# Will this change to a Trainium2 kernel pass its check?

The kernel runs 3 model parts in a row (unet, mamba780, pythia1b) on the 8 cores of one Trainium2 chip. It is written with Tile and Bass and kept as a source tree under src/, which a build step joins into one file. The check builds it, runs it in the instruction-level simulator with the race detector on, and compares the outputs with a reference. The source before the change passes.

## The change

~~~diff
--- a/src/loads.py
+++ b/src/loads.py
@@ -42,7 +42,9 @@
 def project(k):
     return 7, by_chunk(k.s.wmo, k.i["mamba780_w_o"][:, :], 3) + by_chunk(k.s.pup, k.i["pythia1b_w_up"][:, :], 8)
 def tail(k):
-    return 2, by_chunk(k.s.pk, k.i["pythia1b_w_k"][:, :], 2) + by_chunk(k.s.pv, k.i["pythia1b_w_v"][:, :], 2)
+    return 2, by_chunk(k.s.pk, k.i["pythia1b_w_k"][:, :], 2)
+def tail_out(k):
+    return 4, by_chunk(k.s.pv, k.i["pythia1b_w_v"][:, :], 2)
 def norm(k):
     return 6, cache(k.s.val, k.i["pythia1b_v_past"]) + by_chunk(k.s.po, k.i["pythia1b_w_o"][:, :], 2) + by_chunk(k.s.pdown, k.i["pythia1b_w_down"][:, :], 8)
 
--- a/src/mamba/intake.py
+++ b/src/mamba/intake.py
@@ -16,7 +16,6 @@
     mine = bass.ds(k.pid * OUT, OUT)
     nc.sync.dma_start(out=s.xres24[:], in_=k.y0d[CUT:T, mine])
     nc.sync.dma_start(out=s.xres[:], in_=k.y0d[0:T, mine].rearrange("(a p) c -> p a c", p=128))
-    nc.sync.dma_start(out=k.o[0][:, :], in_=k.y0d[:, 0:1280])
 def repeat(k):
     for n in range(2):
         for a in range(5):
--- a/src/mamba/output.py
+++ b/src/mamba/output.py
@@ -1,13 +1,14 @@
-from src.common import exchange
+from src.common import exchange, stream
 from src.common.types import OP, X
 from src.mamba.config import EPS, OUT, TAIL
 INNER = 3072
-def tail(k):
+def tail(k, loads):
     nc, s = k.nc, k.s
     with exchange.opened(k, [s.mg24all[:], s.ss24all[:]], 2) as cc:
         exchange.gather(k, cc, [(s.mg24all[:], s.mg24[:].rearrange("p n t -> p (n t)"), "R p f -> S p R f", None), (s.ss24all[:], s.ss24[:], "R p f -> S (R p) f", None)])
     done = {(k.pe, 2): [s.mg24all[:], s.ss24all[:], s.onesf[:], s.wmo[:]], (k.dve, 2): [s.y1t[:], s.r24[:], s.xres24[:], *k.whole(6, 7)], (k.pool, 1): [s.r24[:], s.mhalf[:]]}
     with k.tc.tile_critical(name="mamba_tail_out", done=done):
+        stream.issue(k, done, loads, [(k.pe, 1)])
         for c in range(24):
             m = nc.tensor.matmul(k.bank(6, TAIL, OUT), lhsT=s.mg24all[:, c // 3, TAIL * (c % 3) : TAIL * (c % 3) + TAIL], rhs=s.wmo[:, c, :], start=c == 0, stop=c == 23)
         m.then_inc(k.pe, 1)
--- a/src/pythia/heads.py
+++ b/src/pythia/heads.py
@@ -13,27 +13,28 @@
         for n in tiles:
             for c in range(CHUNKS):
                 m = t.matmul(k.bank(7, 128, B, B * n), lhsT=s.pup[:, c, 128 * n : 128 * n + 128], rhs=s.hm[:, c, :], start=c == 0, stop=c == CHUNKS - 1)
-        m.then_inc(k.pe, 1)
+        return m
     for n in range(4):
+        m = columns(n)
+    m.then_inc(k.pe, 1)
+    for n in (4, 5):
         m = columns(n)
     m.then_inc(k.pe, 1)
     t.wait_ge(k.dve, 1)
     t.matmul(k.bank(5, 128, 2 * B).rearrange("p (n b) -> p n b", b=B), lhsT=s.pswap[:], rhs=s.qkv[:, 0:4:2, :], start=True, stop=True).then_inc(k.pe, 1)
-    for n in (4, 5):
-        m = columns(n)
-    m.then_inc(k.pe, 1)
-    hidden(range(0, 4))
+    hidden(range(0, 4)).then_inc(k.pe, 1)
     t.wait_ge(k.dve, 4)
     for b in range(B):
         for e in range(2):
             m = t.matmul(k.bank(5, 128, 1, b), lhsT=s.kt[:, e, b, :], rhs=s.qb[:, e, b : b + 1], start=e == 0, stop=e == 1)
     m.then_inc(k.pe, 1)
+    hidden(range(4, 6))
     t.wait_ge(k.dve, 6)
     for e in range(2):
         t.matmul(k.bank(6, B, 1, S), lhsT=s.prod[:, e, :], rhs=s.onesf[:, 0:1], start=e == 0, stop=e == 1)
     t.wait_ge(k.dve, 7)
     t.matmul(k.bank(6, B, S), lhsT=s.st[:], rhs=s.identf[:], start=True, stop=True).then_inc(k.pe, 1)
-    hidden(range(4, 8))
+    hidden(range(6, 8)).then_inc(k.pe, 1)
     t.wait_ge(k.dve, 10)
     t.matmul(k.bank(5, 128, B), lhsT=s.pp[:, 0:S], rhs=s.ident[0:B, 0:B], start=True, stop=True)
     t.wait_ge(k.dve, 11)
@@ -53,14 +54,14 @@
         v.tensor_tensor(dst, src, s.vp[:, b0 : b0 + n].unsqueeze(2).broadcast_to([128, n, B]), OP.add).then_inc(k.dve, 1)
     v.wait_ge(k.pe, 1)
     biased(s.qkv[:, 0:4, :], 6, 0, 4, bq)
-    v.wait_ge(k.pe, 2)
+    v.wait_ge(k.pe, 3)
     v.tensor_scalar(s.rtmp[:], k.bank(5, 128, 2 * B).rearrange("p (n b) -> p n b", b=B), sin, None, OP.mult).then_inc(k.dve, 1)
     v.wait_ge(k.dve, 2)
     v.scalar_tensor_tensor(turned, turned, cos, s.rtmp[:], OP.mult, OP.add).then_inc(k.dve, 1)
     v.wait_ge(k.dve, 3)
     v.tensor_scalar(s.qb[:], s.qkv[:, 0:2, :], SCALE, None, OP.mult).then_inc(k.dve, 1)
     v.scalar_tensor_tensor(s.prod[:], s.qkv[:, 0:2, :], SCALE, s.qkv[:, 2:4, :], OP.mult, OP.mult).then_inc(k.dve, 1)
-    v.wait_ge(k.pe, 3)
+    v.wait_ge(k.pe, 2)
     biased(s.qkv[:, 4:6, :], 6, 4, 2, bq + 4)
     v.wait_ge(k.pe, 5)
     v.tensor_copy(s.st[:], k.bank(5, 128, B)).then_inc(k.dve, 1)
--- a/src/pythia/intake.py
+++ b/src/pythia/intake.py
@@ -2,6 +2,7 @@
 from src.common import exchange, stream
 from src.common.types import OP
 from src.common.vectors import COLS
+from src.common.warm import busy
 from src.pythia.config import B, EPS
 def receive(k):
     s = k.s
@@ -12,7 +13,7 @@
     nc, s = k.nc, k.s
     v = nc.vector
     used = [s.yg[:], s.lst[:], s.lmv[:], s.pn[:], s.hwa[:], s.hwm[:], s.vp[:]]
-    done = {(k.pe, 1): [s.pn[:], s.ident[:]], (k.dve, 10): [s.ha[:]], (k.dve, 14): [s.hm[:], *used, *k.whole(5)], (k.pool, 1): [s.lmv[:], s.mhalf[:]]}
+    done = {(k.pe, 1): [s.pn[:], s.ident[:], s.ones[:], *k.whole(6)], (k.dve, 10): [s.ha[:]], (k.dve, 14): [s.hm[:], *used, *k.whole(5)], (k.pool, 1): [s.lmv[:], s.mhalf[:]]}
     with k.tc.tile_critical(name="pythia_norm", done=done):
         stream.issue(k, done, loads, [(k.dve, 1)])
         for c in range(3):
@@ -27,6 +28,7 @@
         nc.gpsimd.tensor_tensor(s.lmv[:, 3:4], s.lmv[:, 2:3], s.mhalf[0:B], OP.pow).then_inc(k.pool, 1)
         v.wait_ge(k.pool, 1)
         v.tensor_scalar(s.pn[:], s.yg[:, 0:1536], s.lmv[:, 0:1], s.lmv[:, 3:4], OP.subtract, OP.mult).then_inc(k.dve, 1)
+        busy(k, 16, 6)
         nc.tensor.wait_ge(k.dve, 7)
         for c in range(12):
             m = nc.tensor.matmul(k.bank(5, 128, B, B * c), lhsT=s.pn[:, 128 * c : 128 * c + 128], rhs=s.ident[0:B, 0:B], start=True, stop=True)
--- a/src/schedule.py
+++ b/src/schedule.py
@@ -35,7 +35,7 @@
     m_in.local_moves(k)
     m_tail.tail(k, loads.tail(k))
     gates.gate(k, 0)
-    m_out.tail(k)
+    m_out.tail(k, loads.tail_out(k))
     p_in.receive(k)
     cache.turn_keys(k, 6, 12, (6, 7))
     gates.gate(k, 1)
@@ -43,6 +43,7 @@
     gates.grams(k)
 def pythia(k):
     p_in.norm(k, loads.norm(k))
+    k.nc.sync.dma_start(out=k.o[0][:, :], in_=k.y0d[:, 0:1280])
     ssd.mix(k)
     heads.heads(k)
     p_in.residual(k)
~~~

## Review

The change moves the pv load into mamba_tail_out, the output copy into pythia, adds warm work on bank 6 in pythia_norm, and reorders counts in heads.py. How does src/pythia/heads.py set waits and counts before the change?

~~~text
$ cat -n src/pythia/heads.py | sed -n '1,80p'
1	from src.common.tables import ahead
2	from src.common.types import FN, OP, X
3	from src.common.vectors import COLS
4	from src.pythia.config import B, CHUNKS, S, SCALE, UP
5	def tensor_engine(k):
6	    s, t = k.s, k.nc.tensor
7	    def columns(n):
8	        w, e = (s.pq, s.pk, s.pv)[n // 2], n % 2
9	        for c in range(CHUNKS):
10	            m = t.matmul(k.bank(6, 128, B, B * n), lhsT=w[:, c, 128 * e : 128 * e + 128], rhs=s.ha[:, c, :], start=c == 0, stop=c == CHUNKS - 1)
11	        return m
12	    def hidden(tiles):
13	        for n in tiles:
14	            for c in range(CHUNKS):
15	                m = t.matmul(k.bank(7, 128, B, B * n), lhsT=s.pup[:, c, 128 * n : 128 * n + 128], rhs=s.hm[:, c, :], start=c == 0, stop=c == CHUNKS - 1)
16	        m.then_inc(k.pe, 1)
17	    for n in range(4):
18	        m = columns(n)
19	    m.then_inc(k.pe, 1)
20	    t.wait_ge(k.dve, 1)
21	    t.matmul(k.bank(5, 128, 2 * B).rearrange("p (n b) -> p n b", b=B), lhsT=s.pswap[:], rhs=s.qkv[:, 0:4:2, :], start=True, stop=True).then_inc(k.pe, 1)
22	    for n in (4, 5):
23	        m = columns(n)
24	    m.then_inc(k.pe, 1)
25	    hidden(range(0, 4))
26	    t.wait_ge(k.dve, 4)
27	    for b in range(B):
28	        for e in range(2):
29	            m = t.matmul(k.bank(5, 128, 1, b), lhsT=s.kt[:, e, b, :], rhs=s.qb[:, e, b : b + 1], start=e == 0, stop=e == 1)
30	    m.then_inc(k.pe, 1)
31	    t.wait_ge(k.dve, 6)
32	    for e in range(2):
33	        t.matmul(k.bank(6, B, 1, S), lhsT=s.prod[:, e, :], rhs=s.onesf[:, 0:1], start=e == 0, stop=e == 1)
34	    t.wait_ge(k.dve, 7)
35	    t.matmul(k.bank(6, B, S), lhsT=s.st[:], rhs=s.identf[:], start=True, stop=True).then_inc(k.pe, 1)
36	    hidden(range(4, 8))
37	    t.wait_ge(k.dve, 10)
38	    t.matmul(k.bank(5, 128, B), lhsT=s.pp[:, 0:S], rhs=s.ident[0:B, 0:B], start=True, stop=True)
39	    t.wait_ge(k.dve, 11)
40	    t.matmul(k.bank(5, 128, B, 32), lhsT=s.ones[0:B, :], rhs=s.dg[:], start=True, stop=True).then_inc(k.pe, 1)
41	    t.wait_ge(k.dve, 12)
42	    for b in range(B):
43	        for e in range(2):
44	            m = t.matmul(k.bank(6, 128, 1, B * e + b), lhsT=s.val[:, b, 128 * e : 128 * e + 128], rhs=s.ptk[:, b : b + 1], start=True, stop=True)
45	    m.then_inc(k.pe, 1)
46	def vector_engine(k):
47	    s, v = k.s, k.nc.vector
48	    bq, bu = COLS["b_q"][0], COLS["b_up"][0]
49	    cos, sin = (s.vp[:, COLS[n][0] : COLS[n][0] + 1] for n in ("cos", "sin"))
50	    turned = s.qkv[:, 0:4:2, :]
51	    def biased(dst, bank, n0, n, b0):
52	        src = k.bank(bank, 128, B * n, B * n0).rearrange("p (n b) -> p n b", b=B)
53	        v.tensor_tensor(dst, src, s.vp[:, b0 : b0 + n].unsqueeze(2).broadcast_to([128, n, B]), OP.add).then_inc(k.dve, 1)
54	    v.wait_ge(k.pe, 1)
55	    biased(s.qkv[:, 0:4, :], 6, 0, 4, bq)
56	    v.wait_ge(k.pe, 2)
57	    v.tensor_scalar(s.rtmp[:], k.bank(5, 128, 2 * B).rearrange("p (n b) -> p n b", b=B), sin, None, OP.mult).then_inc(k.dve, 1)
58	    v.wait_ge(k.dve, 2)
59	    v.scalar_tensor_tensor(turned, turned, cos, s.rtmp[:], OP.mult, OP.add).then_inc(k.dve, 1)
60	    v.wait_ge(k.dve, 3)
61	    v.tensor_scalar(s.qb[:], s.qkv[:, 0:2, :], SCALE, None, OP.mult).then_inc(k.dve, 1)
62	    v.scalar_tensor_tensor(s.prod[:], s.qkv[:, 0:2, :], SCALE, s.qkv[:, 2:4, :], OP.mult, OP.mult).then_inc(k.dve, 1)
63	    v.wait_ge(k.pe, 3)
64	    biased(s.qkv[:, 4:6, :], 6, 4, 2, bq + 4)
65	    v.wait_ge(k.pe, 5)
66	    v.tensor_copy(s.st[:], k.bank(5, 128, B)).then_inc(k.dve, 1)
67	    v.wait_ge(k.pe, 6)
68	    v.reduce_max(s.sm[:, 0:1], k.bank(6, B, S + 1), axis=X, negate=True).then_inc(k.dve, 1)
69	    v.wait_ge(k.act, 1)
70	    v.reciprocal(s.sm[:, 2:3], s.sm[:, 1:2]).then_inc(k.dve, 1)
71	    v.wait_ge(k.dve, 9)
72	    v.tensor_scalar(s.pp[:, 0 : S + 1], s.pex[:], s.sm[:, 2:3], None, OP.mult).then_inc(k.dve, 1)
73	    v.wait_ge(k.dve, 10)
74	    v.tensor_scalar(s.dg[:], s.ident[0:B, 0:B], s.pp[:, S : S + 1], None, OP.mult).then_inc(k.dve, 1)
75	    v.wait_ge(k.pe, 8)
76	    v.tensor_copy(s.ptk[:], k.bank(5, 128, B)).then_inc(k.dve, 1)
77	    v.tensor_tensor(s.mixf[:], s.qkv[:, 4:6, :], k.bank(5, 128, B, 32).unsqueeze(1).broadcast_to([128, 2, B]), OP.mult).then_inc(k.dve, 1)
78	    biased(s.up[:], 7, 0, UP, bu)
79	    v.wait_ge(k.pe, 9)
80	    v.wait_ge(k.dve, 13)
~~~

In those lines the old order placed columns 4 and 5 after the wait on dve 1; the change places these bank 6 writes before it, beside the vector read of bank 6. What do the remaining lines of src/pythia/heads.py, with its done table, show?

~~~text
$ cat -n src/pythia/heads.py | sed -n '80,150p'
80	    v.wait_ge(k.dve, 13)
81	    v.tensor_tensor(s.mixk[:], s.mixf[:], k.bank(6, 128, 2 * B).rearrange("p (e b) -> p e b", b=B), OP.add).then_inc(k.dve, 1)
82	def heads(k):
83	    nc, s = k.nc, k.s
84	    inner = [s.qkv[:], s.qb[:], s.prod[:], s.st[:], s.pp[:], s.dg[:], s.ptk[:], s.ident[:]]
85	    done = {(k.pe, 3): [s.pq[:], s.pk[:], s.pv[:], s.ha[:]], (k.pe, 7): [s.pup[:], s.hm[:]],
86	            (k.pe, 9): [s.pswap[:], s.identf[:], s.ones[:], s.onesf[:], s.kt[:], s.val[:], *inner, *k.whole(5)],
87	            (k.dve, 15): [*inner, s.vp[:], s.rtmp[:], s.sm[:], s.pex[:], s.mixf[:], s.up[:], s.mixk[:], *k.whole(5, 6, 7)],
88	            (k.act, 2): [s.hid[:], s.up[:], s.pex[:], s.sm[:], s.spare[:], s.mhalf[:]]}
89	    with k.tc.tile_critical(name="pythia_heads", done=done):
90	        tensor_engine(k)
91	        vector_engine(k)
92	        nc.scalar.wait_ge(k.dve, 8)
93	        nc.scalar.activation(s.pex[:], k.bank(6, B, S + 1), FN.Exp, bias=s.sm[:, 0:1], accum_out=s.sm[:, 1:2]).then_inc(k.act, 1)
94	        ahead(k, FN.Gelu_apprx_tanh)
95	        nc.scalar.wait_ge(k.dve, 14)
96	        nc.scalar.activation(s.hid[:], s.up[:], FN.Gelu_apprx_tanh).then_inc(k.act, 1)
~~~

heads keeps its done counts, with (k.pe, 3) releasing the weights and (k.pe, 7) pup and hm. The change also adds busy on bank 6, imported from src/common/warm.py, whose body was not yet seen. Which tiles and which columns of a bank does busy read and write, and does it increment?

~~~text
$ cat -n src/common/warm.py | sed -n '1,30p'
1	def warm(k, n, bank):
2	    busy(k, n, bank).then_inc(k.pe, 1)
3	def busy(k, n, bank):
4	    for _ in range(n):
5	        m = k.nc.tensor.matmul(k.bank(bank), lhsT=k.s.ident[:], rhs=k.s.ones[:, 0:1].broadcast_to([128, 512]), start=True, stop=True)
6	    return m
~~~

busy reads s.ident and s.ones, writes all 512 columns of a bank, and has no increment itself. p_in.norm is where busy is added, on bank 6, before the wait on dve 7. What do the full lines of src/pythia/intake.py show for banks, counts and done?

~~~text
$ cat -n src/pythia/intake.py | sed -n '1,75p'
1	import concourse.bass as bass
2	from src.common import exchange, stream
3	from src.common.types import OP
4	from src.common.vectors import COLS
5	from src.pythia.config import B, EPS
6	def receive(k):
7	    s = k.s
8	    dst = s.yg[:, 0:1536].rearrange("b (r f) -> b r f", r=8)
9	    with exchange.opened(k, [dst], 1) as cc:
10	        exchange.gather(k, cc, [(dst, s.y1t[:], "R p f -> S p R f", None)])
11	def norm(k, loads):
12	    nc, s = k.nc, k.s
13	    v = nc.vector
14	    used = [s.yg[:], s.lst[:], s.lmv[:], s.pn[:], s.hwa[:], s.hwm[:], s.vp[:]]
15	    done = {(k.pe, 1): [s.pn[:], s.ident[:]], (k.dve, 10): [s.ha[:]], (k.dve, 14): [s.hm[:], *used, *k.whole(5)], (k.pool, 1): [s.lmv[:], s.mhalf[:]]}
16	    with k.tc.tile_critical(name="pythia_norm", done=done):
17	        stream.issue(k, done, loads, [(k.dve, 1)])
18	        for c in range(3):
19	            v.bn_stats(s.lst[:, c, :], s.yg[:, 512 * c : 512 * c + 512]).then_inc(k.dve, 1)
20	        v.wait_ge(k.dve, 1)
21	        v.tensor_copy(s.lst[:, 3, :], s.lst[:, 0, :]).then_inc(k.dve, 1)
22	        v.wait_ge(k.dve, 4)
23	        v.bn_aggr(s.lmv[:, 0:2], s.lst[:]).then_inc(k.dve, 1)
24	        v.wait_ge(k.dve, 5)
25	        v.tensor_scalar(s.lmv[:, 2:3], s.lmv[:, 1:2], EPS, None, OP.add).then_inc(k.dve, 1)
26	        nc.gpsimd.wait_ge(k.dve, 6)
27	        nc.gpsimd.tensor_tensor(s.lmv[:, 3:4], s.lmv[:, 2:3], s.mhalf[0:B], OP.pow).then_inc(k.pool, 1)
28	        v.wait_ge(k.pool, 1)
29	        v.tensor_scalar(s.pn[:], s.yg[:, 0:1536], s.lmv[:, 0:1], s.lmv[:, 3:4], OP.subtract, OP.mult).then_inc(k.dve, 1)
30	        nc.tensor.wait_ge(k.dve, 7)
31	        for c in range(12):
32	            m = nc.tensor.matmul(k.bank(5, 128, B, B * c), lhsT=s.pn[:, 128 * c : 128 * c + 128], rhs=s.ident[0:B, 0:B], start=True, stop=True)
33	        m.then_inc(k.pe, 1)
34	        v.wait_ge(k.pe, 1)
35	        turned = k.bank(5, 128, 12 * B).rearrange("p (c b) -> p c b", b=B)
36	        for n, (dst, hw, g, b) in enumerate(((s.ha, s.hwa, "g_a", "b_a"), (s.hm, s.hwm, "g_m", "b_m"))):
37	            g0, b0 = COLS[g][0], COLS[b][0]
38	            for lo, hi in ((0, 12), (12, 16)):
39	                v.tensor_tensor(hw[:, lo:hi, :], turned[:, 0 : hi - lo, :], s.vp[:, g0 + lo : g0 + hi].unsqueeze(2).broadcast_to([128, hi - lo, B]), OP.mult).then_inc(k.dve, 1)
40	            v.wait_ge(k.dve, 9 + 3 * n)
41	            v.tensor_tensor(dst[:], hw[:], s.vp[:, b0 : b0 + 16].unsqueeze(2).broadcast_to([128, 16, B]), OP.add).then_inc(k.dve, 1)
42	        v.tensor_copy(s.yg[:, 1536:2048], s.yg[:, 0:512]).then_inc(k.dve, 1)
43	def residual(k):
44	    nc, s = k.nc, k.s
45	    for n, name in enumerate(("b_o", "b_down")):
46	        nc.sync.dma_start(out=s.bsl[:, n, :], in_=k.i["pythia1b_" + name][:].unsqueeze(0).broadcast_to([B, 256]))
47	    nc.sync.dma_start(out=s.xsl[:], in_=s.yg[:, bass.ds(k.pid * 256, 256)])
48	    with k.tc.tile_critical(name="pythia_residual", done={(k.dve, 2): [s.xb[:], s.bsl[:], s.xsl[:]]}):
49	        nc.vector.tensor_tensor(s.xb[:], s.bsl[:, 0, :], s.bsl[:, 1, :], OP.add).then_inc(k.dve, 1)
50	        nc.vector.wait_ge(k.dve, 1)
51	        nc.vector.tensor_tensor(s.xb[:], s.xb[:], s.xsl[:], OP.add).then_inc(k.dve, 1)
~~~

The norm lines touch only bank 5 otherwise, and the change lists bank 6 at pe 1 with ones and ident. Which pages of docs describe tile_critical?

~~~text
$ grep -rnE 'tile_critical|zero region|start=True|pending.zero' docs
(library or docs, not printed)
~~~

grep pointed to docs/trainium-docs/programming-models/02-tile.md line 118 on. What do done tables promise?

~~~text
$ cat -n docs/trainium-docs/programming-models/02-tile.md | sed -n '114,190p'
(library or docs, not printed)
~~~

For a section with done=, 02-tile.md counts the listed values from the start of the section and leaves it to the kernel to order the body's instructions against each other. Inside pythia_heads, the vector engine reads the results of columns(0) to columns(3) in bank 6 while the changed heads.py lets the tensor engine write those of columns(4) and columns(5) there. What does the psum page say about one bank used by two engines?

~~~text
$ grep -rnE 'same bank|bank (collision|conflict)|two engines|concurrent(ly)?.*bank|bank.*concurrent' docs/trainium-docs/memories/02-psum.md
(library or docs, not printed)
~~~

The grep pointed to docs/trainium-docs/memories/02-psum.md lines 183 to 206, where two engines that use the same bank and the same 32-partition quadrant without an order between them conflict even on different bytes. Which exact pairs does it name?

~~~text
$ cat -n docs/trainium-docs/memories/02-psum.md | sed -n '181,222p'
(library or docs, not printed)
~~~

The conflict decides the verdict if the detector of the simulator reports it. Which lines of the library name PsumBankConflict?

~~~text
$ grep -rnE PsumBankConflict lib/concourse
(library or docs, not printed)
~~~

The grep before pointed to lib/concourse/race_detector.pyi line 44, a class derived from RaceCondition. What does that file say of the accesses it compares?

~~~text
$ cat -n lib/concourse/race_detector.pyi | sed -n '20,75p'
(library or docs, not printed)
~~~

The class in race_detector.pyi counts unordered access by two engines to one PSUM bank and quadrant, reads included, whatever the bytes. Does the check on the changed kernel report that conflict on bank 6 in pythia_heads?

## Verdict

1. heads.py: the tensor engine writes columns(0..3) to bank 6 and increments pe to 1. The vector engine waits for pe 1 (line 54) and reads bank 6 in biased (line 55), giving dve 1.
2. Before, t.wait_ge(k.dve, 1) on line 20 stood ahead of columns(4, 5), so that read ended before bank 6 was written again. Now columns(4, 5) precede this wait, so nothing orders the writes and the read.
3. The bytes differ, but 02-psum.md line 206 and race_detector.pyi line 44 count one bank and quadrant; both accesses cover 128 partitions. Tile puts no waits between the instructions of the section's body. This risk weighs most and should fire as PsumBankConflict, a data race.
4. Swapped counts: pswap is now pe 3 and columns(4, 5) pe 2; the vector waits match. Line 31 still waits for dve 6. hidden(4, 5) is covered by pe 7.
5. busy writes bank 6 in pythia_norm, listed at pe 1 with ones and ident. The norm lines touch only bank 5 otherwise.

Forecast: data race.

## The check

~~~text
tile_stack_unet_mamba780_pythia1b.py: 35 modules, 1558 lines
E   concourse.bass_interp.WorkerRaceCondition: Worker process crashed during simulation: 1 (exit code 1), 2 (exit code 1), 3 (exit code 1), 4 (exit code 1), 5 (exit code 1), 6 (exit code 1), 7 (exit code 1), 8 (exit code 1)
E   Worker 1 raised bass_rust.PsumBankConflict: PSUM bank conflict (core 0): DVE READ(bank6) and the earlier PE WRITE(bank6) both use PSUM bank 6, partitions 0-31, and nothing orders them: the earlier instruction is PE instruction #1288 and engine DVE is only synchronized with PE instructions through #1274. Two engines may not access one 2048-byte PSUM bank within the same 32-partition quadrant at the same time, reads included and whether or not their bytes overlap (here partitions 0-127 on PE and 0-127 on DVE): the bank is one single-ported RAM per partition and the hardware does not arbitrate. On trn2 the NEFF runs to completion and NRT reports TRAINIUM_NC_ERROR_TYPE_PSUM_COLLISION (NRT_EXEC_COMPLETED_WITH_ERR, code 1004), a colliding read can return corrupted data and a colliding Activation or DVE write is mostly dropped; measured for every pairing of a PE write, an Activation read or write and a DVE read or write in one block, clean across quadrants and across banks. Order the two with a semaphore wait, or put them on different banks. (neuron-cc's scheduler fences such pairs, in 
E   Prior Instruction I-2671 :  PE Matmult out=[dt.float32@bank6_set+96:[[512, 128], [1, 24]]] in=[dt.bfloat16@timed_kernel/ha_253_set+312:[[384, 128], [1, 24]], dt.bfloat16@timed_kernel/pv_243_set+3328:[[4096, 128], [1, 128]]] start_tensor_calc=False stop_tensor_calc=False tile_size=(128, 128) tile_position=(0, 0)  layer=timed_kernel
E   Current Instruction I-2928 : DVE TensorTensor wait:S[pe]>=133 out=[dt.float32@timed_kernel/qkv_257_set:[[144, 128], [1, 96]]] in=[dt.float32@bank6_set:[[512, 128], [1, 96]], dt.float32@timed_kernel/vp_121_set+64:[[80, 128], [1, 4], [0, 24]]] op=AluOpType.add  update:S[dve]++1 layer=timed_kernel
E   Prior WRITE AP: PhysicalAccessPattern(ap=[[512, 128], [1, 24]], offset=96, dtype=dt.float32, dynamic_ap_info=None, memref='bank6', memsetref='bank6_set', shape_register=None, bass_ap=None)
E   Current READ AP: PhysicalAccessPattern(ap=[[512, 128], [1, 96]], offset=0, dtype=dt.float32, dynamic_ap_info=None, memref='bank6', memsetref='bank6_set', shape_register=None, bass_ap=None)
E   Prior Instruction Traceback:
E     File "test_sim_stack_unet_mamba780_pythia1b.py", line 1161, in test_tile_stack_unet_mamba780_pythia1b
E       _rtest()
E     File "test_sim_stack_unet_mamba780_pythia1b.py", line 867, in test_tile_stack_unet_mamba780_pythia1b
E       _ret = tile_stack_unet_mamba780_pythia1b_kernel(tc, ins, outs)
E     File "src/main.py:27, in tile_stack_unet_mamba780_pythia1b_kernel
E       schedule__run(k)
E     File "src/schedule.py:10, in schedule__run
E       schedule__pythia(k)
E     File "src/schedule.py:48, in schedule__pythia
E       pythia_heads__heads(k)
E     File "src/pythia/heads.py:91, in pythia_heads__heads
E       pythia_heads__tensor_engine(k)
E     File "src/pythia/heads.py:21, in pythia_heads__tensor_engine
E       m = columns(n)
E     File "src/pythia/heads.py:10, in columns
E       m = t.matmul(k.bank(6, 128, pythia_config__B, pythia_config__B * n), lhsT=w[:, c, 128 * e : 128 * e + 128], rhs=s.ha[:, c, :], start=c == 0, stop=c == pythia_config__CHUNKS - 1)
E   Current Instruction Traceback:
E     File "test_sim_stack_unet_mamba780_pythia1b.py", line 1161, in test_tile_stack_unet_mamba780_pythia1b
E       _rtest()
E     File "test_sim_stack_unet_mamba780_pythia1b.py", line 867, in test_tile_stack_unet_mamba780_pythia1b
E       _ret = tile_stack_unet_mamba780_pythia1b_kernel(tc, ins, outs)
E     File "src/main.py:27, in tile_stack_unet_mamba780_pythia1b_kernel
E       schedule__run(k)
E     File "src/schedule.py:10, in schedule__run
E       schedule__pythia(k)
E     File "src/schedule.py:48, in schedule__pythia
E       pythia_heads__heads(k)
E     File "src/pythia/heads.py:92, in pythia_heads__heads
E       pythia_heads__vector_engine(k)
E     File "src/pythia/heads.py:56, in pythia_heads__vector_engine
E       biased(s.qkv[:, 0:4, :], 6, 0, 4, bq)
E     File "src/pythia/heads.py:54, in biased
E       v.tensor_tensor(dst, src, s.vp[:, b0 : b0 + n].unsqueeze(2).broadcast_to([128, n, pythia_config__B]), common_types__OP.add).then_inc(k.dve, 1)
E   (The other workers' errors are in this exception's `raised`, and on stderr.)
1 failed
~~~

## Finding the cause

The check reports the PsumBankConflict on bank 6 between a matmul of columns(4), at element 96, and the first biased read, so the forecast held. A bank that heads.py leaves free would keep the overlap. Which lines of src use bank 4 or list it in a done table?

~~~text
$ grep -rnE 'bank\(4|bank\(2 \*|whole\([^)]*4|bank\([a-z]|banks' src
src/main.py:24:    k = Kit(tc, ins, outs, s, arena.banks(nc))
src/mamba/intake.py:22:            m = k.nc.tensor.matmul(k.bank(n, 128, T), lhsT=k.s.sel5[:, a, :], rhs=chunk(k.s, 2 * a + n)[0:26], start=a == 0, stop=a == 4)
src/mamba/intake.py:28:        k.nc.vector.tensor_scalar(k.s.xg[:, c, :], chunk(k.s, c) if c < 10 else k.bank(c - 10, 128, T), k.s.gamf[:, c : c + 1], None, OP.mult).then_inc(k.dve, 1)
src/mamba/intake.py:35:        k.nc.scalar.activation(k.s.sq[:, i % 4, :], chunk(k.s, c) if c < 10 else k.bank(c - 10, 128, T), FN.Square).then_inc(k.act, 1)
src/mamba/output.py:28:        done = {(k.pe, 3): [*(m[:] for m in x), s.wmo[:]], (k.pool, 1): [s.r2[:], s.mhalf[:]], (k.dve, 5): [s.ssall[:], s.r2[:], s.xres[:], *k.whole(0, 2, 4)]}
src/mamba/output.py:40:                    m = nc.tensor.matmul(k.bank(2 * tt, 128, OUT), lhsT=x[c % 3][:, c // 3, 128 * tt : 128 * tt + 128], rhs=s.wmo[:, c, :], start=c == 0, stop=c == 23)
src/mamba/output.py:43:                v.scalar_tensor_tensor(getattr(s, f"y1_{tt}")[:], k.bank(2 * tt, 128, OUT), s.r2[:, 3 + tt : 4 + tt], s.xres[:, tt, :], OP.mult, OP.add).then_inc(k.dve, 1)
src/mamba/tail.py:10:    done = {(k.pe, 8): [*every, s.bcall[:], s.nsel[:], s.negmask[:], s.dtv[:], s.identf[:], *k.whole(0, 2, 4, 5, 6)], (k.act, 1): [s.ex24[:], *k.whole(4)],
src/mamba/tail.py:16:            out = k.bank(4, 128, N, N * b).rearrange("p (h t) -> p h t", h=HEADS)
src/mamba/tail.py:29:                m = t.matmul(k.bank(b, 128, 128, 128 * n), lhsT=s.act3[:, n, 128 * b : 128 * b + 128], rhs=s.ident[:], start=True, stop=True)
src/mamba/tail.py:41:        a.activation(s.ex24[:], k.bank(4, 128, 3 * N), FN.Exp).then_inc(k.act, 1)
src/mamba/tail.py:50:            v.tensor_tensor(s.vdt[:, b, :].rearrange("p (h e) -> p h e", h=HEADS), k.bank(b, 128, T).rearrange("p (h e) -> p h e", h=HEADS),
src/mamba/project.py:94:                (k.dve, 26): [*x, s.xg[:], s.gamf[:], s.u[:], s.ub[:], s.rem[:], s.run[:], s.parts[:], s.hi[:], s.rt[:], s.rbc[:], s.gate24[:], s.ones96[:], s.dtc[:], *k.whole(0, 4, 5, 6, 7)],
src/mamba/ssd.py:14:            out = k.bank(2 * (h % 2), 128, n, at)
src/mamba/ssd.py:17:            m = t.matmul(k.bank(2 * (h % 2), 128, 128, at), lhsT=s.ident[:], rhs=s.negmask[:], start=False, stop=True)
src/mamba/ssd.py:22:            m = t.matmul(k.bank(4 + h // 2 % 2, 128, n, T - n)[64 * (h % 2) : 64 * (h % 2) + 64], lhsT=s.vdt[:, b, 64 * h : 64 * h + 64], rhs=s.mm[:, h % 2, at : at + n],
src/mamba/ssd.py:37:        a.activation(s.dx[:, h % 2, :], k.bank(2 * (h % 2), 128, 768), FN.Exp).then_inc(k.act, 1)
src/mamba/ssd.py:55:        v.scalar_tensor_tensor(s.wtmp[:], s.act3[:, n, :], s.skipv[:, n : n + 1], k.bank(4 + n % 2, 128, T), OP.mult, OP.add).then_inc(k.dve, 1)
src/mamba/ssd.py:70:                (k.dve, 16): [*inner, s.gt[:], s.act3[:], s.skipv[:], s.gate[:], s.vm[:], s.ssrow[:], *k.whole(4, 5, 6)]}
src/pythia/cache.py:1:def turn_keys(k, first, last, banks):
src/pythia/cache.py:4:    done = {(k.pe, n): [s.kn[:], s.ident[:]], (k.act, n - n // 2): [s.kt[:], *k.whole(banks[0])], (k.dve, n // 2): [s.kt[:], *k.whole(banks[1])]}
src/pythia/cache.py:11:                m = nc.tensor.matmul(k.bank(banks[i % 2], 128, 128, 128 * q), lhsT=s.kn[:, 2 * g + q // 2, 128 * (q % 2) : 128 * (q % 2) + 128], rhs=s.ident[:], start=True, stop=True)
src/pythia/cache.py:13:            src = k.bank(banks[i % 2]).rearrange("p (q e s) -> p e q s", q=2, e=2)
src/pythia/heads.py:53:        src = k.bank(bank, 128, B * n, B * n0).rearrange("p (n b) -> p n b", b=B)
src/common/warm.py:5:        m = k.nc.tensor.matmul(k.bank(bank), lhsT=k.s.ident[:], rhs=k.s.ones[:, 0:1].broadcast_to([128, 512]), start=True, stop=True)
src/common/kit.py:4:    def __init__(self, tc, ins, outs, s, banks):
src/common/kit.py:5:        self.tc, self.nc, self.i, self.o, self.s, self.banks = tc, tc.nc, ins, outs, s, banks
src/common/kit.py:15:    def bank(self, b, rows=128, cols=512, at=0):
src/common/kit.py:16:        tensor, first = self.banks[b]
src/common/kit.py:19:        return list({id(self.banks[b][0]): self.banks[b][0][:] for b in numbers}.values())
src/common/arena.py:28:def banks(nc):
src/unet/proj.py:14:                (k.dve, 1): [s.y0a[:]], (k.dve, 2): [s.y0b[:], s.x1a[:], s.x1b[:], s.uvec[:], *k.whole(0, 2)], (k.act, 3): [s.y0tok[:], s.pb[:], *k.whole(2, 4, 5)]}
src/unet/proj.py:36:                m = t.matmul(k.bank(4, 128, 128, g * 128), lhsT=s.y0a[:, g * 128 : g * 128 + 128], rhs=s.ident[:], start=True, stop=True)
src/unet/proj.py:45:                m = a.copy(tok[:, g, 0:4, :], k.bank(4, 128, 128, g * 128).rearrange("p (r m) -> p r m", r=4))
src/unet/conv.py:13:        m = k.nc.tensor.matmul(k.bank(2 * tile)[32 * q : 32 * q + 32, lo:hi], lhsT=w[:, j, 5 * c + r, 4 if tile else q : 160 : 5],
src/unet/attention.py:26:        t.matmul(k.bank(tt % 2), lhsT=hd.q[h][0:64, 128 * tt : 128 * tt + 128], rhs=hd.k[h][0:64], start=True, stop=True).then_inc(k.pe, 1)
src/unet/attention.py:29:            m = t.matmul(k.bank(4 + tt // 2, 128, 192, 192 * (tt % 2)), lhsT=x[c % 5][:, c // 5, 128 * tt : 128 * tt + 128], rhs=s.wqkv[:, c, V_OWN : V_OWN + 192],
src/unet/attention.py:63:        a.copy(s.vaug[:, 2 * half : 2 * half + 2, :, 0:64], k.bank(4 + half, 128, 384).rearrange("p (t h e) -> p t h e", t=2, h=3)).then_inc(k.act, 1)
src/unet/attention.py:73:    a.activation(s.mixs[:], k.bank(4, 64, 256), FN.Identity, bias=head(s, "bv_sh")[0:64]).then_inc(k.act, 1)
src/unet/attention.py:80:            v.reduce_max(s.negm[:, 4 * SLOT[h] + tt : 4 * SLOT[h] + tt + 1], k.bank(tt % 2), axis=X, negate=True).then_inc(k.dve, 1)
(42 lines in all)
~~~

The change has shifted some line numbers of heads.py. How do the current numbers of the columns and biased lines in heads.py read?

~~~text
$ grep -rnE 'columns\(|biased\(|done|k\.pe, |whole|def |wait_ge' src/pythia/heads.py
5:def tensor_engine(k):
7:    def columns(n):
12:    def hidden(tiles):
18:        m = columns(n)
19:    m.then_inc(k.pe, 1)
21:        m = columns(n)
22:    m.then_inc(k.pe, 1)
23:    t.wait_ge(k.dve, 1)
24:    t.matmul(k.bank(5, 128, 2 * B).rearrange("p (n b) -> p n b", b=B), lhsT=s.pswap[:], rhs=s.qkv[:, 0:4:2, :], start=True, stop=True).then_inc(k.pe, 1)
25:    hidden(range(0, 4)).then_inc(k.pe, 1)
26:    t.wait_ge(k.dve, 4)
30:    m.then_inc(k.pe, 1)
32:    t.wait_ge(k.dve, 6)
35:    t.wait_ge(k.dve, 7)
36:    t.matmul(k.bank(6, B, S), lhsT=s.st[:], rhs=s.identf[:], start=True, stop=True).then_inc(k.pe, 1)
37:    hidden(range(6, 8)).then_inc(k.pe, 1)
38:    t.wait_ge(k.dve, 10)
40:    t.wait_ge(k.dve, 11)
41:    t.matmul(k.bank(5, 128, B, 32), lhsT=s.ones[0:B, :], rhs=s.dg[:], start=True, stop=True).then_inc(k.pe, 1)
42:    t.wait_ge(k.dve, 12)
46:    m.then_inc(k.pe, 1)
47:def vector_engine(k):
52:    def biased(dst, bank, n0, n, b0):
55:    v.wait_ge(k.pe, 1)
56:    biased(s.qkv[:, 0:4, :], 6, 0, 4, bq)
57:    v.wait_ge(k.pe, 3)
59:    v.wait_ge(k.dve, 2)
61:    v.wait_ge(k.dve, 3)
64:    v.wait_ge(k.pe, 2)
65:    biased(s.qkv[:, 4:6, :], 6, 4, 2, bq + 4)
66:    v.wait_ge(k.pe, 5)
68:    v.wait_ge(k.pe, 6)
70:    v.wait_ge(k.act, 1)
72:    v.wait_ge(k.dve, 9)
74:    v.wait_ge(k.dve, 10)
76:    v.wait_ge(k.pe, 8)
79:    biased(s.up[:], 7, 0, UP, bu)
80:    v.wait_ge(k.pe, 9)
81:    v.wait_ge(k.dve, 13)
83:def heads(k):
(46 lines in all)
~~~

The mix section of src/mamba/ssd.py runs directly before heads and lists banks 4, 5 and 6 at (k.dve, 16). What are the done entries around line 70 and the last bank 4 accesses there?

~~~text
$ cat -n src/mamba/ssd.py | sed -n '8,80p'
8	def tensor_engine(k):
9	    s, t = k.s, k.nc.tensor
10	    def d(h):
11	        if h >= 2:
12	            t.wait_ge(k.act, E[h - 2])
13	        for b, at, n in PAIRS:
14	            out = k.bank(2 * (h % 2), 128, n, at)
15	            t.matmul(out, lhsT=s.sel[:, h, :], rhs=s.parts[:, T - n : T], start=True, stop=False)
16	            t.matmul(out, lhsT=s.parts[:, 128 * b : 128 * b + 128], rhs=s.nsel[:, h : h + 1].broadcast_to([96, n]), start=False, stop=False)
17	            m = t.matmul(k.bank(2 * (h % 2), 128, 128, at), lhsT=s.ident[:], rhs=s.negmask[:], start=False, stop=True)
18	        m.then_inc(k.pe, 1)
19	    def y(h):
20	        t.wait_ge(k.dve, MM[h])
21	        for i, (b, at, n) in enumerate(sorted(PAIRS)):
22	            m = t.matmul(k.bank(4 + h // 2 % 2, 128, n, T - n)[64 * (h % 2) : 64 * (h % 2) + 64], lhsT=s.vdt[:, b, 64 * h : 64 * h + 64], rhs=s.mm[:, h % 2, at : at + n],
23	                         start=i == 0, stop=i == 2)
24	        m.then_inc(k.pe, 1)
25	    def ss(a):
26	        t.wait_ge(k.act, SQ[a])
27	        for tt in range(3):
28	            m = t.matmul(k.bank(6, 128, 1, 3 * a + tt), lhsT=s.msq[:, 128 * tt : 128 * tt + 128], rhs=s.ones[:, 0:1], start=True, stop=True)
29	        m.then_inc(k.pe, 1)
30	    d(0), d(1), y(0), d(2), y(1), d(3), y(2), ss(0), d(4), y(3), d(5), y(4), ss(1), y(5), ss(2)
31	def scalar_engine(k):
32	    s, a = k.s, k.nc.scalar
33	    def exp(h):
34	        a.wait_ge(k.pe, D[h])
35	        if h >= 2:
36	            a.wait_ge(k.dve, MM[h - 2])
37	        a.activation(s.dx[:, h % 2, :], k.bank(2 * (h % 2), 128, 768), FN.Exp).then_inc(k.act, 1)
38	    def square(n):
39	        a.wait_ge(k.dve, W[n] + 1)
40	        if n:
41	            a.wait_ge(k.pe, SS[n - 1])
42	        a.activation(s.msq[:], s.wtmp[:], FN.Square).then_inc(k.act, 1)
43	    exp(0), exp(1), exp(2), square(0), exp(3), exp(4), square(1), exp(5), square(2)
44	def vector_engine(k):
45	    s, v = k.s, k.nc.vector
46	    def mm(h):
47	        v.wait_ge(k.act, E[h])
48	        if h >= 2:
49	            v.wait_ge(k.pe, Y[h - 2])
50	        v.tensor_mul(s.mm[:, h % 2, :], s.dx[:, h % 2, :], s.gt[:]).then_inc(k.dve, 1)
51	    def tile(n):
52	        v.wait_ge(k.pe, Y[2 * n + 1])
53	        if n:
54	            v.wait_ge(k.act, SQ[n - 1])
55	        v.scalar_tensor_tensor(s.wtmp[:], s.act3[:, n, :], s.skipv[:, n : n + 1], k.bank(4 + n % 2, 128, T), OP.mult, OP.add).then_inc(k.dve, 1)
56	        v.wait_ge(k.dve, W[n])
57	        v.tensor_mul(s.wtmp[:], s.wtmp[:], s.gate[:, n, :]).then_inc(k.dve, 1)
58	        v.wait_ge(k.dve, W[n] + 1)
59	        v.tensor_scalar(getattr(s, f"mloc{n}")[:], s.wtmp[:], s.vm[:, G_O + n : G_O + n + 1], None, OP.mult).then_inc(k.dve, 1)
60	    mm(0), mm(1), mm(2), tile(0), mm(3), mm(4), tile(1), mm(5), tile(2)
61	    v.wait_ge(k.pe, SS[2])
62	    v.tensor_copy(s.ssrow[:], k.bank(6, 128, 9)).then_inc(k.dve, 1)
63	def mix(k):
64	    s = k.s
65	    dst = [s.mgall0, s.mgall1, s.mgall2, s.ssall]
66	    src = [s.mloc0, s.mloc1, s.mloc2, s.ssrow]
67	    with exchange.opened(k, [d[:] for d in dst], 4) as cc:
68	        inner = [s.dx[:], s.mm[:], s.wtmp[:], s.msq[:]]
69	        done = {(k.pe, 15): [*inner, s.sel[:], s.nsel[:], s.parts[:], s.ident[:], s.negmask[:], s.vdt[:], s.ones[:]], (k.act, 9): [*inner, *k.whole(0, 2)],
70	                (k.dve, 16): [*inner, s.gt[:], s.act3[:], s.skipv[:], s.gate[:], s.vm[:], s.ssrow[:], *k.whole(4, 5, 6)]}
71	        for n in range(3):
72	            done[(k.dve, W[n] + 2)] = [src[n][:]]
73	        with k.tc.tile_critical(name="mamba_mix", done=done):
74	            tensor_engine(k)
75	            scalar_engine(k)
76	            vector_engine(k)
77	        exchange.gather(k, cc, [(d[:], x[:], "R p f -> S p R f", None) for d, x in zip(dst, src)])
~~~

The grep and the ssd.py lines show bank 4 released by mamba_mix at (k.dve, 16) and used next by mamba_out, which follows pythia_heads in src/schedule.py; heads.py does not name bank 4. Does placing columns 4 and 5 in bank 4, released at (k.dve, 6), let the check pass?

The message names a DVE read of bank 6 from biased (line 56 of heads.py, columns 0 to 95) and an earlier PE write of bank 6 at column 96 from columns(n) (lines 10 and 21), with nothing ordering them. The tensor engine gives pe 1 after columns 0 to 3, and the change then moved columns 4 and 5 ahead of t.wait_ge(k.dve, 1) on line 23, which had held them until that read ended. Both accesses span all 128 partitions of one bank. The moved loop for n in (4, 5) set it off. In bank 4 these columns keep their early place; the vector engine reads them after pe 2 and is done with them at its sixth increment.

~~~diff
--- a/src/pythia/heads.py
+++ b/src/pythia/heads.py
@@ -7,7 +7,7 @@
     def columns(n):
         w, e = (s.pq, s.pk, s.pv)[n // 2], n % 2
         for c in range(CHUNKS):
-            m = t.matmul(k.bank(6, 128, B, B * n), lhsT=w[:, c, 128 * e : 128 * e + 128], rhs=s.ha[:, c, :], start=c == 0, stop=c == CHUNKS - 1)
+            m = t.matmul(k.bank(6 if n < 4 else 4, 128, B, B * n), lhsT=w[:, c, 128 * e : 128 * e + 128], rhs=s.ha[:, c, :], start=c == 0, stop=c == CHUNKS - 1)
         return m
     def hidden(tiles):
         for n in tiles:
@@ -62,7 +62,7 @@
     v.tensor_scalar(s.qb[:], s.qkv[:, 0:2, :], SCALE, None, OP.mult).then_inc(k.dve, 1)
     v.scalar_tensor_tensor(s.prod[:], s.qkv[:, 0:2, :], SCALE, s.qkv[:, 2:4, :], OP.mult, OP.mult).then_inc(k.dve, 1)
     v.wait_ge(k.pe, 2)
-    biased(s.qkv[:, 4:6, :], 6, 4, 2, bq + 4)
+    biased(s.qkv[:, 4:6, :], 4, 4, 2, bq + 4)
     v.wait_ge(k.pe, 5)
     v.tensor_copy(s.st[:], k.bank(5, 128, B)).then_inc(k.dve, 1)
     v.wait_ge(k.pe, 6)
@@ -83,7 +83,7 @@
 def heads(k):
     nc, s = k.nc, k.s
     inner = [s.qkv[:], s.qb[:], s.prod[:], s.st[:], s.pp[:], s.dg[:], s.ptk[:], s.ident[:]]
-    done = {(k.pe, 3): [s.pq[:], s.pk[:], s.pv[:], s.ha[:]], (k.pe, 7): [s.pup[:], s.hm[:]],
+    done = {(k.pe, 3): [s.pq[:], s.pk[:], s.pv[:], s.ha[:]], (k.pe, 7): [s.pup[:], s.hm[:]], (k.dve, 6): k.whole(4),
             (k.pe, 9): [s.pswap[:], s.identf[:], s.ones[:], s.onesf[:], s.kt[:], s.val[:], *inner, *k.whole(5)],
             (k.dve, 15): [*inner, s.vp[:], s.rtmp[:], s.sm[:], s.pex[:], s.mixf[:], s.up[:], s.mixk[:], *k.whole(5, 6, 7)],
             (k.act, 2): [s.hid[:], s.up[:], s.pex[:], s.sm[:], s.spare[:], s.mhalf[:]]}
~~~

The check likely passes: the first biased read of bank 6 no longer meets a tensor engine write there, bank 4 is written before pe 2 and read after it, and Tile orders bank 4 against mamba_mix and mamba_out through the done tables.

~~~text
tile_stack_unet_mamba780_pythia1b.py: 35 modules, 1558 lines
Relative error of output 0 in the simulator: 3.061e-03
Relative error of output 1 in the simulator: 4.607e-03
Relative error of output 2 in the simulator: 5.397e-03
1 passed
~~~

The fix was run again with one part left out at a time (lines of the changed kernel):
- src/pythia/heads.py:10: needed; without it: E   concourse.bass_interp.WorkerRaceCondition: Worker process crashed during simulation: 1 (exit code 1), 2 (exit code 1), 3 (exit code 1), 4 (exit code 1), 5 (exit code 1), 6 (exit code 1), 7 (exit c
- src/pythia/heads.py:65: needed; without it: E   AssertionError: relative error 2.640660e-02 > 2e-2 in output 2
- src/pythia/heads.py:86: not needed, the check passes without it.

What is left of the fix, which passes:

~~~diff
--- a/src/pythia/heads.py
+++ b/src/pythia/heads.py
@@ -7,7 +7,7 @@
     def columns(n):
         w, e = (s.pq, s.pk, s.pv)[n // 2], n % 2
         for c in range(CHUNKS):
-            m = t.matmul(k.bank(6, 128, B, B * n), lhsT=w[:, c, 128 * e : 128 * e + 128], rhs=s.ha[:, c, :], start=c == 0, stop=c == CHUNKS - 1)
+            m = t.matmul(k.bank(6 if n < 4 else 4, 128, B, B * n), lhsT=w[:, c, 128 * e : 128 * e + 128], rhs=s.ha[:, c, :], start=c == 0, stop=c == CHUNKS - 1)
         return m
     def hidden(tiles):
         for n in tiles:
@@ -62,7 +62,7 @@
     v.tensor_scalar(s.qb[:], s.qkv[:, 0:2, :], SCALE, None, OP.mult).then_inc(k.dve, 1)
     v.scalar_tensor_tensor(s.prod[:], s.qkv[:, 0:2, :], SCALE, s.qkv[:, 2:4, :], OP.mult, OP.mult).then_inc(k.dve, 1)
     v.wait_ge(k.pe, 2)
-    biased(s.qkv[:, 4:6, :], 6, 4, 2, bq + 4)
+    biased(s.qkv[:, 4:6, :], 4, 4, 2, bq + 4)
     v.wait_ge(k.pe, 5)
     v.tensor_copy(s.st[:], k.bank(5, 128, B)).then_inc(k.dve, 1)
     v.wait_ge(k.pe, 6)
~~~

## Why

In src/pythia/heads.py the change moved the matmuls of columns(4) and columns(5), which write bank 6, ahead of t.wait_ge(k.dve, 1). The first biased call on the vector engine waits for pe 1, given after columns(3), and reads bank 6. The check raised PsumBankConflict for this read of elements 0 to 95 and the columns(4) write from element 96: both span partitions 0-127, and nothing orders them. With columns(4) and columns(5) in bank 4 and the second biased call reading there, the check passed, also without the added done entry. In these runs disjoint columns of bank 6 did not save an unordered write and read; what held was the wait on dve 1 ahead of the later write, or a separate bank for it.

Read before the verdict: src/pythia/heads.py:1-80, src/pythia/heads.py:80-150, src/common/warm.py:1-30, src/pythia/intake.py:1-75, docs/trainium-docs/programming-models/02-tile.md:114-190, docs/trainium-docs/memories/02-psum.md:181-222, lib/concourse/race_detector.pyi:20-75.
